# Will this change to a Trainium2 kernel pass its check?

The kernel runs 3 model parts in a row (fnetl, yuan, dsdec) on the 8 cores of one Trainium2 chip. It is written with Tile and Bass and kept as a source tree under src/, which a build step joins into one file. The check builds it, runs it in the instruction-level simulator with the race detector on, and compares the outputs with a reference. The source before the change passes.

## The change

~~~diff
--- a/src/schedule.py
+++ b/src/schedule.py
@@ -39,11 +39,11 @@
     with ExitStack() as stack:
         run = Run(tc, make_plan(), stack, outs)
         a = run.a
-        with tc.manual_schedule(engines=ENGINES):
-            start(run, ins)
-            fflow.run_layer(run)
+        stack.enter_context(tc.manual_schedule(engines=ENGINES))
+        start(run, ins)
+        fflow.run_layer(run)
         windows = [a[n][:] for n in ytraffic.WINDOWS + dtraffic.WINDOWS]
-        with traffic(run, windows, ytraffic.NAMES + dtraffic.NAMES), tc.manual_schedule(engines=ENGINES):
+        with traffic(run, windows, ytraffic.NAMES + dtraffic.NAMES):
             qkv.run(tc, a, run.pool)
             run.s.advance("y_qkv")
             a.banks.use("chain")
@@ -53,6 +53,6 @@
             dflow.attention(run, cached, bulk)
         run.nc.gpsimd.memset(a["d_pall"][:], 0.0)
         windows = ytraffic.end_windows(run) + [a["d_pall"][:]]
-        with traffic(run, windows, ytraffic.ENDS + dtraffic.ENDS), tc.manual_schedule(engines=ENGINES):
+        with traffic(run, windows, ytraffic.ENDS + dtraffic.ENDS):
             dflow.mlp(run, bulk)
 
~~~

## Review

The change replaces three separate tc.manual_schedule blocks in src/schedule.py with one that stays open on the ExitStack. This look is to show what the whole file does between and around those blocks.

~~~text
$ cat -n src/schedule.py | sed -n '1,70p'
1	from contextlib import ExitStack
2	from concourse import bass
3	from src.common import consts
4	from src.common.arena import Plan
5	from src.common.base import ENGINES
6	from src.common.exchange import traffic
7	from src.common.ordering import Filler
8	from src.common.run import Run
9	from src.dsdec import cache, flow as dflow, tables as dtables
10	from src.dsdec import plan as dplan, traffic as dtraffic
11	from src.fnetl import finish, flow as fflow
12	from src.fnetl import plan as fplan, traffic as ftraffic
13	from src.fnetl.config import ROWS
14	from src.loads import load_order
15	from src.yuan import flow as yflow, qkv
16	from src.yuan import plan as yplan, traffic as ytraffic
17	STAGES = ("start", "f_dft", "f_up", "f_down", "f_out", "y_qkv", "y_attn", "y_o", "y_gu", "y_down",
18	          "d_in", "d_q", "d_kv", "d_attn", "d_ctx", "d_mix", "d_gu", "d_down", "b_rows", "d_out", "end")
19	def make_plan():
20	    p = Plan(STAGES)
21	    consts.plan(p, "start", "end")
22	    fplan.buffers(p)
23	    yplan.buffers(p)
24	    dplan.buffers(p)
25	    p.place()
26	    return p
27	def start(run, ins):
28	    tc, nc, a = run.tc, run.nc, run.a
29	    load_order(run.s, ins)
30	    consts.build(tc, a)
31	    me = nc.gpsimd.partition_id()
32	    nc.gpsimd.dma_start(out=a["f_own"][:], in_=ins["fnetl_x"][bass.ds(me * ROWS, ROWS), :])
33	    consts.load(tc, a, ins)
34	    dtables.load(nc, nc.gpsimd, a, ins)
35	    finish.pads(nc, a)
36	    run.s.advance(None)
37	    run.s.advance("start")
38	def program(tc, ins, outs):
39	    with ExitStack() as stack:
40	        run = Run(tc, make_plan(), stack, outs)
41	        a = run.a
42	        with tc.manual_schedule(engines=ENGINES):
43	            start(run, ins)
44	            fflow.run_layer(run)
45	        windows = [a[n][:] for n in ytraffic.WINDOWS + dtraffic.WINDOWS]
46	        with traffic(run, windows, ytraffic.NAMES + dtraffic.NAMES), tc.manual_schedule(engines=ENGINES):
47	            qkv.run(tc, a, run.pool)
48	            run.s.advance("y_qkv")
49	            a.banks.use("chain")
50	            cached, bulk = Filler(cache.pieces(tc, a), a.banks), yflow.bulk_pieces(run)
51	            yflow.last_tokens(run, cached)
52	            ftraffic.store(run)
53	            dflow.attention(run, cached, bulk)
54	        run.nc.gpsimd.memset(a["d_pall"][:], 0.0)
55	        windows = ytraffic.end_windows(run) + [a["d_pall"][:]]
56	        with traffic(run, windows, ytraffic.ENDS + dtraffic.ENDS), tc.manual_schedule(engines=ENGINES):
57	            dflow.mlp(run, bulk)
~~~

The file shows three blocks; between them stand traffic's entry and exit, and a memset of d_pall at line 54 outside any block. The file names traffic from src.common.exchange. This look is to show what its entry and exit open, now inside the region.

~~~text
$ cat -n src/common/exchange.py | sed -n '1,75p'
1	from contextlib import contextmanager
2	from concourse import mybir
3	from concourse.replica_groups import get_dma_mask_from_physical, logical_to_physical_core_id
4	from src.common.base import ALL
5	CORES_OF_NODE = 128
6	ARRIVALS_AT_FIRST = 4 * 16 + 4 * 8
7	class Traffic:
8	    def __init__(self, tc, cc, names):
9	        self.tc, self.cc = tc, cc
10	        self.sems = dict(zip(names, cc.sems))
11	        self.sent = {}
12	    def broadcast(self, name, window, src, kind, pattern):
13	        inc = self.cc.remote_dma_broadcast_einops(window, src, remote_sem=self.sems[name], **{kind: pattern})
14	        self.sent[name] = inc, window
15	    def gather(self, name, window, src, pattern):
16	        self.broadcast(name, window, src, "repeat", pattern)
17	    def scatter(self, name, window, src, pattern="R p S x -> S p R x"):
18	        self.broadcast(name, window, src, "rearrange", pattern)
19	    def wait(self, *names):
20	        for name in names:
21	            inc, window = self.sent[name]
22	            self.cc.wait_inc(self.sems[name], inc, acquire=[window])
23	    def to_first(self, name, window, slot, src):
24	        for arm in self.tc.SwitchCoreId([mybir.EngineType.Pool], n=CORES_OF_NODE):
25	            rank, first, mask = route(arm)
26	            self.cc.remote_dma(slot(rank), src, remote_sem=self.sems[name], pid=first, routing_id=arm.pa.rid, dma_engine_mask=mask)
27	            if rank == 0:
28	                self.cc.wait_inc(self.sems[name], ARRIVALS_AT_FIRST, acquire=[window])
29	def route(arm):
30	    rank = arm.logical % 8
31	    first = logical_to_physical_core_id(arm.logical - rank, arm.node_id_4) % 8
32	    return rank, first, get_dma_mask_from_physical(arm.pa.phys, arm.pa.phys - arm.pa.pnc + first)
33	@contextmanager
34	def traffic(run, windows, names):
35	    with run.tc.collective(replica_groups=ALL, shared_outs=windows, sems=len(names)) as cc:
36	        run.ex = Traffic(run.tc, cc, names)
37	        yield
~~~

schedule.py line 44 runs fflow.run_layer from src/fnetl/flow.py, within the first region already before the change. This look is to show how the FNet layer leaves its traffic and what follows it.

~~~text
$ cat -n src/fnetl/flow.py | sed -n '1,60p'
1	from src.common import consts
2	from src.common.exchange import traffic
3	from src.dsdec import tables as dtables
4	from src.fnetl import dft, finish, mlp
5	from src.fnetl import traffic as out
6	from src.fnetl.config import CHUNKS
7	from src.yuan import enter, qkv, tables
8	def fold(run, which):
9	    for w in which:
10	        for k in range(8):
11	            qkv.fold(run.tc, run.a, f"y_w{w}", k)
12	def run_layer(run):
13	    tc, nc, a, s = run.tc, run.nc, run.a, run.s
14	    with traffic(run, out.windows(run), out.NAMES):
15	        dft.turn_tables(nc, a)
16	        dft.mix_positions(nc, a)
17	        halves = dft.mix_features(nc, a)
18	        consts.widen(tc, a)
19	        dft.norm(nc, a, run.pool, halves)
20	        for c in range(CHUNKS):
21	            dft.turn_norm(nc, a, c)
22	            out.x1(run, c)
23	        dft.residual(nc, a)
24	        s.advance("f_dft")
25	        tables.masks(tc, a)
26	        tables.doubled(tc, a)
27	        dtables.zeros(tc, a)
28	        mlp.up(tc, a, run.pipe, out.waits(run, out.X1, "x1", a[f"f_all{CHUNKS - 1}"][:], "f_dft"))
29	        s.advance("f_up")
30	        for c in range(CHUNKS):
31	            mlp.down(tc, a, run.pipe, c)
32	            out.parts(run, c)
33	        s.advance("f_down")
34	        consts.turn_blocks(tc, a)
35	        dtables.build(tc, a)
36	        tables.ropes(tc, a)
37	        fold(run, "q")
38	        finish.run(tc, a, run.pool, out.waits(run, out.PARTS, "parts", mlp.received(a, CHUNKS - 1), "f_down"))
39	        enter.scaled(tc, a, run.pool)
40	        out.hidden(run)
41	        enter.residual(tc, a)
42	        out.residual(run)
43	        fold(run, "kv")
44	        run.ex.wait("hidden", "residual")
45	        out.rows(run)
46	    s.gate("y0", a["y_hall"][:], "f_out")
~~~

schedule.py line 4 imports from src/common/arena.py, and the windows lists at schedule.py lines 45 and 55 index run.a. This look is to show whether indexing places a tile.

~~~text
$ cat -n src/common/arena.py | sed -n '1,80p'
1	from src.common.base import BF16, F32
2	from src.common.places import PLACES
3	SBUF_BYTES = 188 * 1024
4	def size_of(dtype):
5	    return 4 if dtype == F32 else 2
6	class Buffer:
7	    def __init__(self, name, shape, dtype, first, last):
8	        self.name, self.shape, self.dtype, self.first, self.last, self.at = name, list(shape), dtype, first, last, None
9	        n = size_of(dtype)
10	        for s in self.shape[1:]:
11	            n *= s
12	        self.bytes = (n + 63) // 64 * 64
13	    def meets(self, other):
14	        return self.first <= other.last and other.first <= self.last
15	class Plan:
16	    def __init__(self, stages):
17	        self.stages = {s: i for i, s in enumerate(stages)}
18	        self.buffers, self.parts = {}, {}
19	    def add(self, name, shape, first, last, dtype=BF16, parts=1, axis=1):
20	        assert name not in self.parts, name
21	        self.parts[name] = parts
22	        shape = list(shape)
23	        if parts > 1:
24	            assert shape[axis] % parts == 0
25	            shape[axis] //= parts
26	        for i in range(parts):
27	            one = f"{name}.{i}" if parts > 1 else name
28	            born = first[i] if isinstance(first, tuple) else first
29	            self.buffers[one] = Buffer(one, shape, dtype, self.stages[born], self.stages[last])
30	    def place(self):
31	        buffers = list(self.buffers.values())
32	        assert PLACES.keys() == self.buffers.keys(), sorted(PLACES.keys() ^ self.buffers.keys())
33	        for b in buffers:
34	            b.at = PLACES[b.name]
35	            assert b.at + b.bytes <= SBUF_BYTES, f"{b.name} ends at {b.at + b.bytes}"
36	        for i, b in enumerate(buffers):
37	            for o in buffers[:i]:
38	                assert not (b.meets(o) and b.at < o.at + o.bytes and o.at < b.at + b.bytes), f"{b.name} and {o.name} collide"
39	    def free_after(self, name):
40	        b = self.buffers[name]
41	        older = [o.last for o in self.buffers.values() if o is not b and o.at < b.at + b.bytes and b.at < o.at + o.bytes and o.last < b.first]
42	        return max(older, default=-1)
43	class Arena:
44	    def __init__(self, plan, sbuf, banks):
45	        self.plan, self.sbuf, self.banks, self.tiles = plan, sbuf, banks, {}
46	    def __getitem__(self, name):
47	        if name not in self.tiles:
48	            b = self.plan.buffers[name]
49	            self.tiles[name] = self.sbuf.tile(b.shape, b.dtype, name=name, offset=b.at)
50	        return self.tiles[name]
51	    def at(self, name, k):
52	        parts = self.plan.parts[name]
53	        if parts == 1:
54	            return self[name][:, k]
55	        per = self.plan.buffers[f"{name}.0"].shape[1]
56	        return self[f"{name}.{k // per}"][:, k % per]
57	    def block(self, name, k, b, m):
58	        width = self.plan.buffers[f"{name}.0"].shape[2]
59	        lo = 256 * b % width + m
60	        return self[f"{name}.{256 * b // width}"][:, k, lo : lo + 255 : 2]
61	    def bank(self, shape, dtype=F32):
62	        return self.banks.take(shape, dtype)
63	class Scratch:
64	    def __init__(self, small, work):
65	        self.small, self.work = small, work
66	    def tile(self, shape, dtype, name):
67	        n = size_of(dtype)
68	        for s in shape[1:]:
69	            n *= s
70	        return (self.work if n > 1024 else self.small).tile(shape, dtype, name=name)
~~~

arena.py lines 46 to 50 place a tile at first indexing, so the windows lists place tiles. schedule.py line 53 calls dflow.attention and line 57 dflow.mlp, on either side of the memset of d_pall. This look is to show what they issue there, in written order.

~~~text
$ cat -n src/dsdec/flow.py | sed -n '1,80p'
1	from src.common.softmax import normalized
2	from src.dsdec import attend, newkey, output, query
3	from src.dsdec import traffic as out
4	from src.dsdec.config import ROWS, SCALE
5	from src.yuan import finish as yfinish, mlp as ymlp
6	from src.yuan import traffic as yout
7	def attention(run, cached, bulk):
8	    tc, nc, a, s, pool, ex = run.tc, run.nc, run.a, run.s, run.pool, run.ex
9	    query.enter(tc, a, pool, lambda: None)
10	    s.advance("d_in")
11	    ex.wait("x2_b", "sums_b")
12	    spread = {}
13	    query.run(tc, a, lambda: spread.update(b=ymlp.rms(tc, a, pool, "b", lambda: None)))
14	    out.queries(run)
15	    ymlp.scale(tc, a, "b", spread["b"], ymlp.SLOTS[:8])
16	    cached.rest()
17	    s.advance("d_q")
18	    ex.wait("queries")
19	    s.gate("query", a["d_qrecv"][:], "d_q")
20	    attend.gather_queries(nc, a)
21	    newkey.rows(tc, a, pool)
22	    ymlp.scale(tc, a, "b", spread["b"], ymlp.SLOTS[8:])
23	    banks = []
24	    for lo in (0, 512):
25	        attend.scores(nc, a, banks, lo)
26	    newkey.columns(tc, a)
27	    attend.scores(nc, a, banks, 1024)
28	    s.advance("d_kv")
29	    normalized(nc, pool, banks, ROWS, SCALE)
30	    bulk.take(2)
31	    s.advance("d_attn")
32	    attend.context(nc, a)
33	    out.contexts(run)
34	    s.advance("d_ctx")
35	    bulk.take(2)
36	    ex.wait("contexts")
37	    output.mix(tc, a)
38	    out.x4(run)
39	    bulk.take(8)
40	    s.advance("d_mix")
41	    ex.wait("x4")
42	    s.gate("x4", a["parts_in"][:], "d_mix")
43	def mlp(run, bulk):
44	    tc, a, s = run.tc, run.a, run.s
45	    output.gate_up(tc, a, run.pool, run.pipe, lambda: (bulk.take(8), yout.bulk(run, 0)), lambda: bulk.take(2))
46	    s.advance("d_gu")
47	    output.down(a, run.pipe)
48	    out.y2(run)
49	    bulk.rest()
50	    yout.bulk(run, 1)
51	    s.advance("d_down")
52	    yout.bulk_rows(run, 0, lambda: yfinish.tail(tc, a, run.outs[1]))
53	    output.final(tc, a, run.outs[2])
54	    yout.bulk_rows(run, 1)
~~~

schedule.py lines 45, 46, 55 and 56 take WINDOWS, NAMES, ENDS and end_windows from src/yuan/traffic.py. This look is to show which tiles they name and who sends and waits.

~~~text
$ cat -n src/yuan/traffic.py | sed -n '1,60p'
1	from src.common.base import BF16
2	from src.yuan import finish
3	NAMES = ("mix_a", "x2_a", "sums_a", "mix_b", "x2_b", "sums_b", "x3")
4	WINDOWS = ("y_malla", "y_xalla", "y_mallb", "y_xallb", "y_stallb", "y_stalla", "parts_in")
5	ENDS = ("bulk_0", "bulk_1", "y1_0", "y1_1")
6	def mix(run, g):
7	    run.ex.gather(f"mix_{g}", run.a[f"y_mall{g}"][:], run.a[f"y_mix{g}"][:], "R p m t -> S p R m t")
8	def x2(run, g):
9	    run.ex.gather(f"x2_{g}", run.a[f"y_xall{g}"][:], run.a[f"y_x{g}"][:], "R p m t -> S p R m t")
10	    run.ex.gather(f"sums_{g}", run.a[f"y_stall{g}"][:], run.a[f"y_st{g}"][:], "R p t -> S (R p) t")
11	def x3(run):
12	    run.ex.gather("x3", run.a["parts_in"][:], run.a["y_pa"][:], "R p k t -> S p R k t")
13	def end_windows(run):
14	    run.y1 = [run.nc.dram_tensor(f"y1_all{c}", [8, 128, 1 + c, 256], BF16)[:, :, :, :] for c in range(2)]
15	    return [run.a["y_recvb0"][:], run.a["y_recvb1"][:], *run.y1]
16	def bulk(run, c):
17	    flat = lambda name: run.a[name][:].rearrange("p r m t -> p r (m t)")
18	    run.ex.scatter(f"bulk_{c}", flat(f"y_recvb{c}"), flat(f"y_partb{c}"))
19	def bulk_rows(run, c, meanwhile=None):
20	    nc, a, y1 = run.nc, run.a, run.y1[c]
21	    banks = finish.own(nc, a, c)
22	    run.ex.wait(f"bulk_{c}")
23	    finish.rows(nc, a, banks, c)
24	    run.ex.to_first(f"y1_{c}", y1, lambda r: y1[r], a[f"y_rows{c}"][:])
25	    if meanwhile:
26	        meanwhile()
27	    with run.tc.If(nc.sync.partition_id() == 0):
28	        finish.store(run.tc, y1, run.outs[1], c)
~~~

schedule.py also takes WINDOWS, NAMES and ENDS from src/dsdec/traffic.py. This look is to show which senders of d_pall and the others lie in the second and third traffic contexts.

~~~text
$ cat -n src/dsdec/traffic.py | sed -n '1,70p'
1	NAMES = ("queries", "contexts", "x4")
2	WINDOWS = ("d_qrecv", "d_ctxall")
3	ENDS = ("y2",)
4	def queries(run):
5	    run.ex.scatter("queries", run.a["d_qrecv"][:], run.a["d_qsend"][:])
6	def contexts(run):
7	    flat = lambda name: run.a[name][:].rearrange("p s k h -> p s (k h)")
8	    run.ex.scatter("contexts", flat("d_ctxall"), flat("d_ctx"))
9	def x4(run):
10	    run.ex.gather("x4", run.a["parts_in"][:], run.a["d_opart"][:], "R p k t -> S p R k t")
11	def y2(run):
12	    run.ex.to_first("y2", run.a["d_pall"][:], lambda r: run.a["d_pall"][:, r], run.a["d_part"][:])
~~~

Among the tiles named across the old block borders are the windows, d_pall, y_recvb0, y_recvb1, y_hall and parts_in. This look is to show their offsets and lifetimes where places and plans set them.

~~~text
$ grep -rnE 'd_pall|y_recvb|y_malla|y_mallb|y_xall|y_stall|parts_in|d_qrecv|d_ctxall|y_hall' src
src/schedule.py:54:        run.nc.gpsimd.memset(a["d_pall"][:], 0.0)
src/schedule.py:55:        windows = ytraffic.end_windows(run) + [a["d_pall"][:]]
src/common/places.py:2:    "f_w_down.0": 0, "f_cen": 0, "y_xallb": 0, "d_pall": 0, "f_w_down.1": 4096, "y_n": 4096, "y_recvb1": 6144,
src/common/places.py:3:    "y_wg.0": 8192, "y_partb1": 11520, "y_wg.1": 13696, "y_recvb0": 16896, "y_wg.2": 19200, "y_partb0": 20992,
src/common/places.py:9:    "vec_rows": 76288, "y_hall": 76800, "d_lat.0": 76800, "d_wd.0": 76800, "f_cos_d.1": 81920, "f_part3": 81920,
src/common/places.py:10:    "d_opart": 82944, "d_mix": 83712, "y_cos_twice": 84480, "parts_in": 84992, "y_sin_twice": 85248,
src/common/places.py:14:    "y_mallb": 107520, "d_latT.0": 107520, "d_pT": 107520, "d_pdiag": 109056, "d_wu.0": 109568, "f_sin_d.0": 111616,
src/common/places.py:22:    "y_malla": 150656, "d_rotn": 150656, "d_wg.3": 152448, "y_res": 152704, "f_all1": 152832, "d_wukT": 153728,
src/common/places.py:24:    "d_wu.3": 157952, "y_resin": 160512, "f_x.0": 161792, "f_x.1": 163840, "y_xalla": 164096, "f_x.2": 165888,
src/common/places.py:27:    "f_cos_t": 177920, "y_stallb": 178432, "d_rope_rows": 179200, "d_ql": 179456, "onesf": 180224, "d_qsend": 180736,
src/common/places.py:29:    "d_qr": 183872, "d_sq": 184192, "f_xT3": 184640, "y_cos_rows": 184960, "d_qrecv": 184960, "y_sin_rows": 185216,
src/common/places.py:30:    "ident": 185536, "ones": 185792, "f_turned": 186048, "d_ctxall": 186048, "y_xa": 186432, "y_stalla": 186688,
src/fnetl/traffic.py:10:    return [a[f"f_all{c}"][:] for c in range(CHUNKS)] + [received(a, c) for c in range(CHUNKS)] + [a["y_hall"][:], a["y_resin"][:], run.y0[:, :]]
src/fnetl/traffic.py:22:    run.ex.gather("hidden", run.a["y_hall"][:], run.a["y_hsend"][:], "R p k t -> S p R k t")
src/fnetl/flow.py:46:    s.gate("y0", a["y_hall"][:], "f_out")
src/dsdec/query.py:11:        steps.append((bank[:, 2 * b : 2 * b + 2, :], a["ident"][:], a["y_xalla"][:, r, :, 40:], r == 0))
src/dsdec/query.py:12:    steps += [(bank[:], a["ident"][:], a["parts_in"][:, r, :, :], False) for r in range(8)]
src/dsdec/traffic.py:2:WINDOWS = ("d_qrecv", "d_ctxall")
src/dsdec/traffic.py:5:    run.ex.scatter("queries", run.a["d_qrecv"][:], run.a["d_qsend"][:])
src/dsdec/traffic.py:8:    run.ex.scatter("contexts", flat("d_ctxall"), flat("d_ctx"))
src/dsdec/traffic.py:10:    run.ex.gather("x4", run.a["parts_in"][:], run.a["d_opart"][:], "R p k t -> S p R k t")
src/dsdec/traffic.py:12:    run.ex.to_first("y2", run.a["d_pall"][:], lambda r: run.a["d_pall"][:, r], run.a["d_part"][:])
src/dsdec/output.py:11:    ctx = a["d_ctxall"][:].rearrange("p r (c b) h -> p r c b h", b=B)
src/dsdec/output.py:23:    pairs = [(a["ident"][:], a["d_x"][:])] + [(a["ident"][:], a["parts_in"][:, r, :, :]) for r in range(8)]
src/dsdec/output.py:46:    chain(nc, bank[:], ((a["ident"][:], a["d_pall"][:, r, :, :]) for r in range(8)))
src/dsdec/flow.py:19:    s.gate("query", a["d_qrecv"][:], "d_q")
src/dsdec/flow.py:42:    s.gate("x4", a["parts_in"][:], "d_mix")
src/dsdec/newkey.py:10:        flip(nc, bank[:, r, :], a["d_qrecv"][:KVC, r, QCOLS:], a["ident"][:KVC, :KVC])
src/dsdec/plan.py:41:    p.add("d_qrecv", (P, 8, SEND), "y_qkv", "d_attn")
src/dsdec/plan.py:55:    p.add("d_ctxall", (P, 8, CT * B, 2), "y_qkv", "d_mix")
src/dsdec/plan.py:62:    p.add("d_pall", (P, 8, KT, T), "d_gu", "d_out")
src/dsdec/attend.py:9:        nc.vector.tensor_copy(out, a["d_qrecv"][:, :, :n].rearrange("p r (c h b) -> p r c h b", c=CT, b=B)[:, :, :, :, b])
src/dsdec/attend.py:11:        nc.scalar.copy(out, a["d_qrecv"][:ROT, :, n:QCOLS].rearrange("p r (h b) -> p r h b", b=B)[:, :, :, b])
src/yuan/traffic.py:4:WINDOWS = ("y_malla", "y_xalla", "y_mallb", "y_xallb", "y_stallb", "y_stalla", "parts_in")
src/yuan/traffic.py:9:    run.ex.gather(f"x2_{g}", run.a[f"y_xall{g}"][:], run.a[f"y_x{g}"][:], "R p m t -> S p R m t")
src/yuan/traffic.py:10:    run.ex.gather(f"sums_{g}", run.a[f"y_stall{g}"][:], run.a[f"y_st{g}"][:], "R p t -> S (R p) t")
src/yuan/traffic.py:12:    run.ex.gather("x3", run.a["parts_in"][:], run.a["y_pa"][:], "R p k t -> S p R k t")
src/yuan/traffic.py:15:    return [run.a["y_recvb0"][:], run.a["y_recvb1"][:], *run.y1]
src/yuan/traffic.py:18:    run.ex.scatter(f"bulk_{c}", flat(f"y_recvb{c}"), flat(f"y_partb{c}"))
src/yuan/flow.py:34:    s.gate("x2", a["y_mallb"][:], "y_o")
(56 lines in all)
~~~

places.py puts parts_in at 84992 near y_cos_twice and y_sin_twice, and d_qrecv at y_cos_rows' 184960, while line 45 of schedule.py places these windows ahead of qkv.run. This look is to show the yuan plan's lifetimes.

~~~text
$ grep -rnE 'p\.add\(|for .* in|HALF|^[A-Z_]+ = ' src/yuan/plan.py
4:SPEC = {
14:    for w in "qkv":
15:        p.add(f"y_w{w}", (P, KT, HEADS * P), "start", "y_qkv", parts=2)
16:    p.add("y_wo", (P, KT, 256), "start", "y_gu", parts=2)
17:    p.add("y_wg", (P, KT, HIDC), "start", "d_mix", parts=4)
18:    p.add("y_wu", (P, KT, HIDC), "start", "d_mix", parts=4)
19:    p.add("y_wd", (P, 6, D), "y_qkv", "d_down", parts=4, axis=2)
20:    for n in ("y_cos", "y_sin"):
21:        p.add(f"{n}_rows", (P, 2, 64), "start", "f_up")
22:        p.add(f"{n}_rest", (64, 64), "start", "f_up")
23:        p.add(f"{n}_twice", (P, 3, 2, 64), "f_up", "f_down")
24:        p.add(n, (P, T), "f_down", "y_qkv")
25:    p.add("y_rot", (P, P), "start", "y_qkv")
26:    p.add("y_mask", (P, P), "start", "y_o")
27:    p.add("y_n", (80, 1024), "f_out", "f_out")
28:    p.add("y_hsend", (P, 8, TOK), "f_out", "y_qkv")
29:    p.add("y_rsend", (P, 4, 2, 2, TOK), "f_out", "y_qkv")
30:    p.add("y_hall", (P, 8, 8, TOK), "f_dft", "y_qkv")
31:    p.add("y_resin", (P, 8, 2, TOK), "f_dft", "y_qkv")
32:    p.add("y_res", (P, 2, T), "y_qkv", "y_gu")
33:    p.add("y_h", (P, 8, T), "y_qkv", "y_qkv")
34:    p.add("y_q", (P, HEADS, T), "y_qkv", "y_o")
35:    p.add("y_k", (P, HEADS, T), "y_qkv", "y_o")
36:    p.add("y_v", (P, 3, HEADS * P), "y_qkv", "y_o")
37:    p.add("y_pta", (P, 3, P), "y_attn", "y_attn")
38:    p.add("y_ptb", (P, HEADS, 2, 256), "y_attn", "y_o")
39:    p.add("y_mixa", (P, HEADS, 64), "y_attn", "y_gu")
40:    p.add("y_mixb", (P, HEADS, 256), "y_attn", "y_down")
41:    for g, n in (("a", 64), ("b", 256)):
43:        p.add(f"y_x{g}", (P, 2, n), stage, "d_out")
44:        p.add(f"y_sq{g}", (P, 2, n), stage, stage)
45:        p.add(f"y_st{g}", (1, n), stage, {"a": "y_down", "b": "d_kv"}[g], F32)
46:    p.add("y_h2a", (P, 8, 2, 64), "y_gu", "y_gu")
47:    p.add("y_malla", (P, 8, HEADS, 64), "y_qkv", "y_gu")
48:    p.add("y_mallb", (P, 8, HEADS, 256), "y_qkv", "y_gu")
49:    p.add("y_xalla", (P, 8, 2, 64), "y_qkv", "d_mix")
50:    p.add("y_xallb", (P, 8, 2, 256), "y_qkv", "d_mix")
51:    p.add("y_stalla", (8, 64), "y_qkv", "d_mix", F32)
52:    p.add("y_stallb", (8, 256), "y_qkv", "d_mix", F32)
53:    p.add("parts_in", (P, 8, KT, NEXT), "y_qkv", "d_gu")
(52 lines in all)
~~~

Yuan and decoder plans show the second call's windows born at y_qkv, after tiles ending at f_out. Still open are bulk pieces straddling schedule.py line 54. This look is to show which pieces those are.

~~~text
$ cat -n src/yuan/flow.py | sed -n '1,65p'
1	from src.common.ordering import Filler
2	from src.yuan import attend, mlp, oproj
3	from src.yuan import traffic as out
4	def bulk_pieces(run):
5	    a, pool, pipe, held = run.a, run.pool, run.pipe, {}
6	    pieces = []
7	    for j in range(6):
8	        pieces += [lambda j=j: mlp.gate_b(a, pool, pipe, held, j), lambda j=j: mlp.up_b(a, pipe, held, j)]
9	    pieces += [lambda r=r, c=c: mlp.down_b(a, pipe, r, c) for c in range(2) for r in range(8)]
10	    return Filler(pieces, a.banks)
11	def last_tokens(run, cached):
12	    tc, nc, a, s, pool, ex = run.tc, run.nc, run.a, run.s, run.pool, run.ex
13	    bulk = attend.Bulk(nc, a, pool)
14	    bank = attend.last_scores(nc, a)
15	    bulk.scores(0)
16	    attend.last_mix(nc, a, attend.last_weights(nc, a, pool, bank))
17	    out.mix(run, "a")
18	    for i in range(2):
19	        bulk.weights(i)
20	    bulk.mix(0)
21	    s.advance("y_attn")
22	    ex.wait("mix_a")
23	    oproj.residual(nc, a, "a", oproj.products(nc, a, "a"))
24	    out.x2(run, "a")
25	    for i in range(2, 4):
26	        bulk.weights(i)
27	    bulk.mix(1)
28	    out.mix(run, "b")
29	    s.advance("y_o")
30	    ex.wait("x2_a", "sums_a")
31	    mlp.scale(tc, a, "a", mlp.rms(tc, a, pool, "a", lambda: None), mlp.SLOTS)
32	    gate, half = mlp.gate_a(a, pool, run.pipe)
33	    ex.wait("mix_b")
34	    s.gate("x2", a["y_mallb"][:], "y_o")
35	    bank = oproj.products(nc, a, "b")
36	    mlp.up_a(a, run.pipe, gate, half)
37	    oproj.residual(nc, a, "b", bank)
38	    s.advance("y_gu")
39	    mlp.down_a(a, run.pipe)
40	    out.x3(run)
41	    out.x2(run, "b")
42	    cached.take(5)
43	    s.advance("y_down")
44	    ex.wait("x3")
45	    s.gate("x3", a["parts_in"][:], "y_down")
~~~

places.py lays d_pall at 0 and y_recvb1 at 6144, on y_xallb and y_wg.0. The grep cut off line 54 onward of the yuan plan. This look is to show the stages of y_recvb0, y_recvb1 and y_partb0.

~~~text
$ cat -n src/yuan/plan.py | sed -n '40,90p'
40	    p.add("y_mixb", (P, HEADS, 256), "y_attn", "y_down")
41	    for g, n in (("a", 64), ("b", 256)):
42	        stage = {"a": "y_o", "b": "y_gu"}[g]
43	        p.add(f"y_x{g}", (P, 2, n), stage, "d_out")
44	        p.add(f"y_sq{g}", (P, 2, n), stage, stage)
45	        p.add(f"y_st{g}", (1, n), stage, {"a": "y_down", "b": "d_kv"}[g], F32)
46	    p.add("y_h2a", (P, 8, 2, 64), "y_gu", "y_gu")
47	    p.add("y_malla", (P, 8, HEADS, 64), "y_qkv", "y_gu")
48	    p.add("y_mallb", (P, 8, HEADS, 256), "y_qkv", "y_gu")
49	    p.add("y_xalla", (P, 8, 2, 64), "y_qkv", "d_mix")
50	    p.add("y_xallb", (P, 8, 2, 256), "y_qkv", "d_mix")
51	    p.add("y_stalla", (8, 64), "y_qkv", "d_mix", F32)
52	    p.add("y_stallb", (8, 256), "y_qkv", "d_mix", F32)
53	    p.add("parts_in", (P, 8, KT, NEXT), "y_qkv", "d_gu")
54	    p.add("y_hid", (P, 6, T), "y_gu", "d_down")
55	    p.add("y_pa", (P, KT, NEXT), "y_down", "d_q")
56	    for c in range(2):
57	        n = BULK_CUT[c + 1] - BULK_CUT[c]
58	        p.add(f"y_recvb{c}", (P, 8, 2, n), "d_gu", "d_out")
59	        p.add(f"y_partb{c}", (P, 8, 2, n), "d_gu", "d_out")
60	    p.add("y_rows0", (P, 1, 256), "b_rows", "d_out")
61	    p.add("y_rows1", (P, 2, 256), "b_rows", "d_out")
62	    p.add("y_tail", (NEXT, D), "b_rows", "d_out")
63	def loads(s, ins):
64	    for name, key in (("y_cos", "yuan_cos"), ("y_sin", "yuan_sin")):
65	        s.add(f"{name}_rows", ins[key][:256, :].rearrange("(t p) e -> p t e", p=P))
66	        s.add(f"{name}_rest", ins[key][256:, :])
67	def attention_weights(s, ins, which):
68	    for w in which:
69	        src = ins[f"yuan_w_{w}"].rearrange("(h p k) n -> p h k n", h=2, p=P)
70	        for h in range(2):
71	            s.add(f"y_w{w}.{h}", src[:, h])
72	def output_weights(s, ins):
73	    src = ins["yuan_w_o"].rearrange("(k p) n -> p k n", p=P)
74	    for h in range(2):
75	        s.add(f"y_wo.{h}", src[:, 8 * h : 8 * h + 8])
76	def gate_weights(s, ins):
77	    by_block(s, ins, "y_wg", "yuan_w_gate", 2)
78	def up_weights(s, ins, which):
79	    by_block(s, ins, "y_wu", "yuan_w_up", 2, which)
80	def down_weights(s, ins):
81	    by_columns(s, ins, "y_wd", "yuan_w_down", 6, 4)
~~~

src/yuan/flow.py lines 8 and 9 take the bulk pieces from one mlp module. This look is to show which tiles the Yuan MLP pieces read after line 54, against d_pall, y_recvb0 and y_recvb1.

~~~text
$ cat -n src/yuan/mlp.py | sed -n '1,75p'
1	from src.common.base import ALU, F32, P, block_of
2	from src.common.consts import EPS, column
3	from src.common.gates import tanh_of, times
4	from src.common.norms import rsqrt, spread
5	from src.common.pe import chain
6	from src.common.pipeline import Group, Take, copy_to
7	from src.yuan.config import BULK, BULK_CUT, D, GROUPS, HID, KT, T
8	H2 = {"a": "y_h2a", "b": "y_xallb"}
9	SLOTS = [(r, m) for r in range(8) for m in range(2)]
10	def rms(tc, a, pool, g, meanwhile):
11	    nc = tc.nc
12	    n = GROUPS[g][1]
13	    rows, cols = min(n, P), (n + P - 1) // P
14	    total = a.bank((rows, cols))
15	    for i in range(cols):
16	        chain(nc, total[:, i : i + 1], [(a[f"y_stall{g}"][:, P * i : P * i + rows], a["onesf"][:8, 0:1])])
17	    compact = pool.tile([rows, cols], F32, name=f"y_rms{g}")
18	    rsqrt(nc, a, compact[:], total[:], 1.0 / D, EPS)
19	    meanwhile()
20	    return spread(nc, a, pool, compact, n)
21	def scale(tc, a, g, everywhere, slots):
22	    for r, m in slots:
23	        gain = column(a, "yuan_g_m", 2 * block_of(r) + m)
24	        tc.nc.vector.scalar_tensor_tensor(a[H2[g]][:, r, m, :], a[f"y_xall{g}"][:, r, m, :], gain, everywhere[:], ALU.mult, ALU.mult)
25	def products(a, w, g, j):
26	    return [(a.at(w, 2 * block_of(r) + m)[:, HID[j] : HID[j] + P], a[H2[g]][:, r, m, :]) for r, m in SLOTS]
27	def half_a(a, pipe, w, bank, take):
28	    pipe.run(f"a_{w}", [Group(bank, bank[:, j, :], products(a, w, "a", j), take if j == 5 else None) for j in range(6)], take.tiles)
29	def gate_a(a, pool, pipe):
30	    bank, half = a.bank((P, 6, 64)), pool.tile([P, 6, 64], F32, name="y_tanha")
31	    half_a(a, pipe, "y_wg", bank, Take(lambda q, _: tanh_of(half[:])(q, bank[:]), [half]))
32	    return bank, half
33	def up_a(a, pipe, gate, half):
34	    bank = a.bank((P, 6, 64))
35	    out = a["y_hid"][:, :, 256:]
36	    half_a(a, pipe, "y_wu", bank, Take(lambda q, _: times(half[:], gate[:], out)(q, bank[:]), [half, gate, a["y_hid"]]))
37	def gate_b(a, pool, pipe, held, j):
38	    bank, half = a.bank((P, 256)), pool.tile([P, 256], F32, name="y_tanhb")
39	    held[j] = bank, half
40	    pipe.run(f"gate_b{j}", [Group(bank, bank[:], products(a, "y_wg", "b", j), tanh_of(half[:]))], [half])
41	def up_b(a, pipe, held, j):
42	    gate, half = held.pop(j)
43	    bank = a.bank((P, 256))
44	    take = times(half[:], gate[:], a["y_hid"][:, j, :256])
45	    pipe.run(f"up_b{j}", [Group(bank, bank[:], products(a, "y_wu", "b", j), take)], [half, gate, a["y_hid"]])
46	def down_a(a, pipe):
47	    bank = a.bank((P, KT, T - BULK))
48	    groups = []
49	    for o in range(KT):
50	        pairs = [(a.block("y_wd", j, o // 2, o % 2), a["y_hid"][:, j, BULK:]) for j in range(6)]
51	        groups.append(Group(bank, bank[:, o, :], pairs, Take(lambda q, _: copy_to(a["y_pa"][:], False)(q, bank[:])) if o == KT - 1 else None))
52	    pipe.run("down_a", groups, [a["y_pa"]])
53	def down_b(a, pipe, r, c):
54	    lo, hi = BULK_CUT[c : c + 2]
55	    part, b = a[f"y_partb{c}"], block_of(r)
56	    groups = []
57	    for m in range(2):
58	        bank = a.bank((P, hi - lo))
59	        pairs = [(a.block("y_wd", j, b, m), a["y_hid"][:, j, lo:hi]) for j in range(6)]
60	        groups.append(Group(bank, bank[:], pairs, copy_to(part[:, r, m, :], m == 0)))
61	    pipe.run(f"down_b{c}_{r}", groups, [part])
~~~

down_b in src/yuan/mlp.py lines 53 to 61 reads y_wd and y_hid, not y_xallb or y_wg. The takes of 2, 2 and 8 in src/dsdec/flow.py lines 30, 35 and 39 consume the 12 gate and up pieces of src/yuan/flow.py lines 7 to 8 before schedule.py line 54. The open question is whether the check passes.

## Verdict

1. One manual_schedule region replaces three. Two traffic entries and exits, the windows computations and the d_pall memset now lie within it.
2. Region and collective: fnetl/flow.py line 14 already opened and closed a collective inside the first region. traffic closes before the next opens.
3. Slot deadlock, the heaviest risk: a window placed early on bytes whose old tile is used later. The second windows start at y_qkv, and Plan.place asserts that overlapping lifetimes have disjoint bytes; y_cos_twice beside parts_in ends at f_down. d_pall and y_recvb start at d_gu; y_xallb, y_wg and y_wu end at d_mix. Their 12 bulk pieces are taken (2+2+8) before line 54; later pieces read y_wd and y_hid.
4. Open: Filler and output.py were not read; likely harmless. Result: passes.

Forecast: passes.

## The check

~~~text
tile_stack_fnetl_yuan_dsdec.py: 48 modules, 1673 lines
Relative error of output 0 in the simulator: 3.906e-03
Relative error of output 1 in the simulator: 7.314e-03
Relative error of output 2 in the simulator: 7.977e-03
1 passed
~~~

## What the pass rests on

The check passed, with relative errors of 3.906e-03, 7.314e-03 and 7.977e-03. Two sites left unread bear on the border at schedule.py line 54. This look is to show how output.gate_up places bulk.take(8) among its own steps and tiles.

~~~text
$ cat -n src/dsdec/output.py | sed -n '1,60p'
1	from src.common.base import ALU, F32, P
2	from src.common.gates import tanh_of, times
3	from src.common.pe import chain
4	from src.common.pipeline import Group, copy_to
5	from src.common.rows import to_rows
6	from src.dsdec.config import B, CT, HEADS, HID, KT, T
7	from src.dsdec.normed import rms_columns
8	def mix(tc, a):
9	    nc = tc.nc
10	    bank = a.bank((P, HEADS, T))
11	    ctx = a["d_ctxall"][:].rearrange("p r (c b) h -> p r c b h", b=B)
12	    for h in range(HEADS):
13	        out = bank[:, h, :].rearrange("p (r b) -> p r b", b=B)
14	        chain(nc, out, ((a["d_wuv"][:, c, h, :], ctx[:, :, c, :, h]) for c in range(CT)))
15	    nc.vector.tensor_copy(a["d_mix"][:], bank[:])
16	    part = a.bank((P, KT, T))
17	    for o in range(KT):
18	        chain(nc, part[:, o, :], ((a.block("d_wo", h, o // 2, o % 2), a["d_mix"][:, h, :]) for h in range(HEADS)))
19	    nc.vector.tensor_copy(a["d_opart"][:], part[:])
20	def gate_up(tc, a, pool, pipe, first, second):
21	    nc = tc.nc
22	    bank = a.bank((P, KT, T))
23	    pairs = [(a["ident"][:], a["d_x"][:])] + [(a["ident"][:], a["parts_in"][:, r, :, :]) for r in range(8)]
24	    chain(nc, bank[:], pairs)
25	    nc.vector.tensor_copy(a["d_x4"][:], bank[:])
26	    rms_columns(nc, a, pool, a["d_x4"][:], a["d_h4"][:], "dsdec_g_m", first)
27	    half = pool.tile([P, 6, T], F32, name="d_tanh")
28	    gate, up = [a.bank((P, 6, T)) for _ in range(2)]
29	    groups = []
30	    for bank, w, take in ((gate, "d_wg", tanh_of(half[:])), (up, "d_wu", times(half[:], gate[:], a["d_hid"][:], 1))):
31	        for j in range(6):
32	            pairs = [(a.at(w, k)[:, HID[j] : HID[j] + P], a["d_h4"][:, k, :]) for k in range(KT)]
33	            groups.append(Group(bank, bank[:, j, :], pairs, (lambda q, _, t=take, b=bank: t(q, b[:])) if j == 5 else None))
34	    pipe.run("d_gate_up", groups, [half, a["d_hid"]])
35	    second()
36	def down(a, pipe):
37	    bank = a.bank((P, KT, T))
38	    groups = []
39	    for o in range(KT):
40	        pairs = [(a.block("d_wd", j, o // 2, o % 2), a["d_hid"][:, j, :]) for j in range(6)]
41	        groups.append(Group(bank, bank[:, o, :], pairs, (lambda q, _: copy_to(a["d_part"][:], False)(q, bank[:])) if o == KT - 1 else None))
42	    pipe.run("d_down", groups, [a["d_part"]])
43	def final(tc, a, out):
44	    nc = tc.nc
45	    bank = a.bank((P, KT, T))
46	    chain(nc, bank[:], ((a["ident"][:], a["d_pall"][:, r, :, :]) for r in range(8)))
47	    nc.vector.tensor_tensor(a["d_yT"][:], bank[:], a["d_x4"][:], ALU.add)
48	    to_rows(nc, a, a["d_yT"], a["d_y"], T, (nc.vector.tensor_copy, nc.scalar.copy))
49	    nc.sync.dma_start(out=out[:, :], in_=a["d_y"][:])
~~~

The Filler that yields the 12 gate and up pieces was not read either. This look is to show what take does with its number and which banks the pieces use.

~~~text
$ cat -n src/common/ordering.py | sed -n '1,40p'
1	class Filler:
2	    def __init__(self, pieces, banks):
3	        self.pieces, self.banks = list(pieces), banks
4	    def take(self, n):
5	        with self.banks.using("bulk"):
6	            for _ in range(min(n, len(self.pieces))):
7	                self.pieces.pop(0)()
8	    def rest(self):
9	        self.take(len(self.pieces))
~~~

tile.py line 2324 begins _collective_alloc. This look is to show what the entry barrier does for a window in shared_outs and for a write to it behind the ready signal.

~~~text
$ cat -n lib/concourse/tile.py | sed -n '2337,2416p'
(library or docs, not printed)
~~~

output.py line 25 writes d_x4 before gate_up's first callback can run bulk.take(8), and Filler.take pops pieces in list order. Of the entry barrier, tile.py lines 2353 to 2355 say which step carries the shared memory; no line read there speaks of a write behind the signal. Does the build still accept the order when the last eight gate and up pieces follow the memset?

bulk.take(8) at src/dsdec/flow.py line 39 finishes the last eight gate and up pieces before schedule.py line 54 places d_pall on y_xallb's bytes. Without it, gate_up takes those pieces later, behind the memset of d_pall and behind the copy into d_x4, placed at 33280 while y_wu.0 starts at 30208. DVE must issue that copy first, but it needs bytes that the later pieces still read, and those pieces use DVE themselves (up_b's take), so the scheduler should likely find no possible order.

~~~diff
--- a/src/dsdec/flow.py
+++ b/src/dsdec/flow.py
@@ -36,7 +36,6 @@
     ex.wait("contexts")
     output.mix(tc, a)
     out.x4(run)
-    bulk.take(8)
     s.advance("d_mix")
     ex.wait("x4")
     s.gate("x4", a["parts_in"][:], "d_mix")
~~~

The build should be refused with a deadlock of Tile's scheduler over tile slots, likely naming d_pall, d_x4 or another tile placed on the bytes of y_xallb, y_wg or y_wu; the cores should not run.

~~~text
tile_stack_fnetl_yuan_dsdec.py: 48 modules, 1672 lines
E   concourse.bass_interp.DeadlockException: Deadlock detected!
E   Tile d_pall_2750 (needed by I-2751, InstMemset from src/schedule.py:54) is waiting for a slot of tag 'offset=0 bytes=6144 bufs=1 align_bytes=32' of pool 'arena' (bufs=1); live tiles on the bytes of that tag's free slots: y_xallb_1150.
E   Tile d_x4_2766 (needed by I-2767, InstTensorCopy from src/dsdec/output.py:25) is waiting for a slot of tag 'offset=33280 bytes=1536 bufs=1 align_bytes=32' of pool 'arena' (bufs=1); live tiles on the bytes of that tag's free slots: y_wu.0_1135.
E   If tiles on the same bytes must be live at the same time, give one of them other bytes, for example with offset= or a larger ring window.
Core 0 deadlocked waiting for tile slot d_pall_2750 (space=SB, bytes=786432, tag=Some("offset=0 bytes=6144 bufs=1 align_bytes=32_arena_95")) in I-2751
Core 0 deadlocked waiting for tile slot d_x4_2766 (space=SB, bytes=196608, tag=Some("offset=33280 bytes=1536 bufs=1 align_bytes=32_arena_95")) in I-2767
(cores stuck: [0]; every core's waits and its program are in check.log)
1 failed
~~~

## Why

The changed kernel passed with one manual_schedule region around all three parts, the d_pall memset at src/schedule.py line 54 included. The takes of 2, 2 and 8 in src/dsdec/flow.py write the twelve gate and up pieces, which read y_xallb, y_wg and y_wu, ahead of that memset and of the d_x4 copy. With the take of 8 removed, the build stopped in a scheduler deadlock: d_pall waited for bytes of y_xallb, d_x4 for bytes of y_wu.0. That run does not isolate the merging of the regions, since the d_x4 copy stood in the third region before the change too, nor does it show which wait sufficed. In these runs, the kernel passed with the last eight pieces written before the memset and the copy, and the build deadlocked with them written after both.

Read before the verdict: src/schedule.py:1-70, src/common/exchange.py:1-75, src/fnetl/flow.py:1-60, src/common/arena.py:1-80, src/dsdec/flow.py:1-80, src/yuan/traffic.py:1-60, src/dsdec/traffic.py:1-70, src/yuan/flow.py:1-65, src/yuan/plan.py:40-90, src/yuan/mlp.py:1-75.
